# Will this change to a Trainium2 kernel pass its check?

The kernel runs 3 model parts in a row (swinl, fnetl, tinyllama) on the 8 cores of one Trainium2 chip. It is written with Tile and Bass and kept as a source tree under src/, which a build step joins into one file. The check builds it, runs it in the instruction-level simulator with the race detector on, and compares the outputs with a reference. The source before the change passes.

## The change

~~~diff
--- a/src/common/exchange.py
+++ b/src/common/exchange.py
@@ -46,4 +46,6 @@
     def settle(self):
         for arm in self.net.tc.SwitchCoreId([ENG.Pool], n=128):
             self.cc.wait_inc(self.sem("sent"), self.sent[arm.logical % CORES], block_collective=True)
+            if arm.logical % CORES:
+                self.cc.wait_inc(self.sem("pl"), 2 * self.gains[f"j{arm.logical % CORES}"], block_collective=True)
 
--- a/src/schedule.py
+++ b/src/schedule.py
@@ -16,7 +16,7 @@
 from src.tinyllama.run import llama
 STAGES = ["s_load", "s_qkv", "s_attn", "s_proj", "s_up", "s_down", "s_out",
           "f_mix", "f_norm", "f_up", "f_down", "f_end", "t_norm", "t_up", "t_down", "t_end"]
-EXCHANGES = ["att", "h2", "part0", "part1", "y", "x", "pq0", "pq1", "hc", "hr", "fc", "fr", "tn", "tx", "fy", "tp", "ty"]
+EXCHANGES = ["att", "h2", "part0", "part1", "y", "x", "pq0", "pq1", "hc", "hr", "fc", "fr", "tn", "tx", "fy", "tp", "ty"] + [f"{a}{r}" for a in "jk" for r in range(1, 8)] + ["pl"]
 def make_plan(vec):
     plan = Plan(STAGES)
     plan_consts(plan, STAGES[0], STAGES[-1])
--- a/src/swinl/plan.py
+++ b/src/swinl/plan.py
@@ -41,5 +41,8 @@
     for n in range(2):
         plan.add(f"s_part_in{n}", [P, c.HALF], BF, first, "s_down")
     plan.add("s_y_all", [P, 8, c.D], BF, first, "t_end")
-    return ["s_att_in", "s_h2_in", "s_part_in0", "s_part_in1", "s_y_all"]
+    for x in "jk":
+        for r in range(1, 8):
+            plan.add(f"s_probe_{x}{r}", [P, 32], BF, first, "t_end")
+    return [f"s_probe_{x}{r}" for x in "jk" for r in range(1, 8)] + ["s_att_in", "s_h2_in", "s_part_in0", "s_part_in1", "s_y_all"]
 
--- a/src/swinl/run.py
+++ b/src/swinl/run.py
@@ -23,6 +23,20 @@
     s_qkv.norm_in(net)
     first.turn(net)
     build_flip(net)
+from concourse.replica_groups import get_cc_xor_peer_info
+def probe(net, x, src, order):
+    for i in order:
+        for arm in net.tc.SwitchCoreId([ENG.Pool], n=128):
+            rank = arm.logical % 8
+            if rank == i:
+                peer = get_cc_xor_peer_info(arm.logical, rank)
+                net.ex.cc.remote_dma(net[f"s_probe_{x}{i}"][:], src, remote_sem=net.ex.sem(f"{x}{i}"), local_sem=net.ex.sem("pl"), pid=peer.peer_pid,
+                                   routing_id=peer.peer_routing_id, dma_engine_mask=peer.peer_dma_mask)
+                net.ex.gains[f"{x}{i}"] = peer.peer_dma_mask.bit_count()
+    for i in order:
+        for arm in net.tc.SwitchCoreId([ENG.Pool], n=128):
+            if arm.logical % 8 == 0:
+                net.ex.cc.wait_inc(net.ex.sem(f"{x}{i}"), net.ex.gains[f"{x}{i}"], block_collective=True)
 def swin(net, stream):
     ex = net.ex
     _, early, late, last = net.vec.groups
@@ -56,6 +70,7 @@
     attend.soften(net, 1, 3)
     sent = s_proj.peer_tokens(net)
     ex.swap("att", net["s_att_in"][:], net["s_att"][:])
+    probe(net, "j", net["flip"][:, 0:32], (1, 4, 5, 2, 3, 6, 7))
     stream.issue("fnet", f_load.load_mix(net) + f_load.load_mlp(net), gate=sent)
     preload(net, ACT.Gelu_apprx_tanh)
     for g in (2, 3):
@@ -77,6 +92,7 @@
     for n in range(2):
         s_mlp.partial(net, n)
         ex.swap(f"part{n}", net[f"s_part_in{n}"][:], net[f"s_part{n}"][:])
+    probe(net, "k", net["flip"][:, 0:32], (1, 4, 5, 2, 3, 6, 7))
     s_mlp.own(net, 1, slice(0, 8))
     s_mlp.finish(net, 0)
     s_mlp.own(net, 1, slice(8, None))
~~~

## Review

The change adds probe transfers "j" and "k" and a wait on the semaphore "pl" in settle. The first question is how the exchange class in src/common/exchange.py counts increments and sets gains and sent.

~~~text
$ cat -n src/common/exchange.py | sed -n '1,60p'
1	from concourse.replica_groups import get_cc_xor_peer_info
2	from src.common.base import CORES, ENG, GROUPS
3	class Exchange:
4	    def __init__(self, net, names, buffers):
5	        self.net, self.slot = net, {n: i for i, n in enumerate([*names, "sent"])}
6	        self.held = net.tc.collective(replica_groups=GROUPS, sems=len(self.slot), shared_outs=[b[:] for b in buffers])
7	        self.cc = self.held.__enter__()
8	        self.gains = {}
9	        self.sent = dict.fromkeys(range(CORES), 0)
10	        self.from_others = 3 * 16 + 4 * 8
11	    def close(self):
12	        self.held.__exit__(None, None, None)
13	    def sem(self, name):
14	        return self.cc.sems[self.slot[name]]
15	    def gather(self, name, every, mine):
16	        return self.cc.remote_dma_broadcast_einops(every, mine, remote_sem=self.sem(name), repeat="R p f -> S p R f")
17	    def gather_rows(self, name, every, mine):
18	        return self.cc.remote_dma_broadcast_einops(every, mine, remote_sem=self.sem(name), repeat="R p f -> S (R p) f")
19	    def turn(self, name, got, sent):
20	        return self.cc.remote_dma_broadcast_einops(got, sent, remote_sem=self.sem(name), rearrange="R P S F -> S P R F")
21	    def wait(self, name, count, *buffers, block=False):
22	        return self.cc.wait_inc(self.sem(name), count, acquire=list(buffers), block_collective=block)
23	    def send_pieces(self, name, pieces_of, to):
24	        gains = {}
25	        for arm in self.net.tc.SwitchCoreId([ENG.Pool], n=128):
26	            rank = arm.logical % CORES
27	            pieces = pieces_of(rank)
28	            if not pieces:
29	                continue
30	            target = to(rank) if callable(to) else to
31	            peer = get_cc_xor_peer_info(arm.logical, rank ^ target)
32	            for dst, src in pieces:
33	                self.cc.remote_dma(dst, src, remote_sem=self.sem(name), local_sem=self.sem("sent"), pid=peer.peer_pid,
34	                                   routing_id=peer.peer_routing_id, dma_engine_mask=peer.peer_dma_mask)
35	            gains[rank] = len(pieces) * peer.peer_dma_mask.bit_count()
36	        self.gains[name] = self.gains.get(name, 0) + sum(gains.values())
37	        for rank, n in gains.items():
38	            self.sent[rank] += n
39	    def swap(self, name, dst, src):
40	        self.send_pieces(name, lambda r: [(dst, src)], lambda r: r ^ 1)
41	        self.wait(name, 16, dst)
42	    def ended(self, *sources):
43	        (count,) = set(self.sent.values())
44	        self.cc.wait_inc(self.sem("sent"), count, acquire_for_writing=list(sources), block_collective=True)
45	        self.sent = dict.fromkeys(self.sent, 0)
46	    def settle(self):
47	        for arm in self.net.tc.SwitchCoreId([ENG.Pool], n=128):
48	            self.cc.wait_inc(self.sem("sent"), self.sent[arm.logical % CORES], block_collective=True)
~~~

exchange.py lines 5 and 6 give each listed name one semaphore plus "sent", and settle at lines 46 to 48 is a Pool wait per core. The next question is where settle, ended, EXCHANGES, gains and the flip tile are used across src/.

~~~text
$ grep -rnE 'settle\(|ended\(|EXCHANGES|\.gains|"flip"|build_flip|Exchange\(|part_in|shared_outs' src
src/swinl/mlp.py:28:    add_peer(net, f"s_part_in{n}", n, stop=True)
src/swinl/plan.py:42:        plan.add(f"s_part_in{n}", [P, c.HALF], BF, first, "s_down")
src/swinl/plan.py:44:    return ["s_att_in", "s_h2_in", "s_part_in0", "s_part_in1", "s_y_all"]
src/swinl/run.py:3:from src.common.consts import build_first, build_flip, build_rest, build_zeros
src/swinl/run.py:25:    build_flip(net)
src/swinl/run.py:79:        ex.swap(f"part{n}", net[f"s_part_in{n}"][:], net[f"s_part{n}"][:])
src/swinl/attend.py:15:        nc.tensor.matmul(out[:, s, :], net["flip"][:], bias, start=s % 2 == 0, stop=False, skip_group_check=True)
src/schedule.py:19:EXCHANGES = ["att", "h2", "part0", "part1", "y", "x", "pq0", "pq1", "hc", "hr", "fc", "fr", "tn", "tx", "fy", "tp", "ty"]
src/schedule.py:36:        net.ex = ex = Exchange(net, EXCHANGES, [net.tile(n) for n in received])
src/common/consts.py:8:    plan.add("flip", [P, P], BF, first, last)
src/common/consts.py:18:def build_flip(net):
src/common/consts.py:19:    nc, flip = net.nc, net.tile("flip")
src/common/exchange.py:6:        self.held = net.tc.collective(replica_groups=GROUPS, sems=len(self.slot), shared_outs=[b[:] for b in buffers])
src/common/exchange.py:8:        self.gains = {}
src/common/exchange.py:36:        self.gains[name] = self.gains.get(name, 0) + sum(gains.values())
src/common/exchange.py:42:    def ended(self, *sources):
src/common/exchange.py:46:    def settle(self):
src/tinyllama/run.py:22:    ex.settle()
src/tinyllama/run.py:24:        ex.wait("y", ex.gains["y"], net["s_y_all"][:])
src/tinyllama/run.py:26:        ex.wait("fy", ex.gains["fy"], net["f_rows_r"][:])
src/tinyllama/run.py:28:        ex.wait("ty", ex.gains["ty"], rows[:])
src/fnetl/run.py:13:    ex.ended(*(net[n][:] for n in ("s_att", "s_h2T", "s_part0", "s_part1")))
~~~

The question is what stands before and after each inserted probe in src/swinl/run.py.

~~~text
$ cat -n src/swinl/run.py | sed -n '1,80p'
1	from src.common.banks import ALL_BANKS
2	from src.common.base import ACT, ENG
3	from src.common.consts import build_first, build_flip, build_rest, build_zeros
4	from src.common.filler import warm
5	from src.common.tables import preload
6	from src.fnetl import load as f_load
7	from src.swinl import attend, config as s_config, load as s_load, mlp as s_mlp, proj as s_proj, qkv as s_qkv
8	from src.tinyllama import config as t_config, load as t_load
9	def start(net, stream):
10	    first, early, late, _ = net.vec.groups
11	    qkv = s_load.load_qkv(net)
12	    build_zeros(net)
13	    net.read_core([ENG.PE, ENG.DVE, ENG.Pool])
14	    stream.issue("first", s_load.load_x(net) + qkv[:1] + early.loads(net) + qkv[1:])
15	    preload(net, ACT.Exp)
16	    stream.issue("bias", first.loads(net) + s_load.load_bias(net, 0) + s_load.load_bias(net, 1), queue=net.nc.scalar)
17	    build_first(net)
18	    for name, n in (("s_bo", s_config.D), ("s_bd", s_config.D), ("t_got", 8 * t_config.OUT)):
19	        s_load.clear(net, name, n)
20	    stream.issue("attention", s_load.load_wo(net) + s_load.load_rows(net) + late.loads(net))
21	    stream.issue("mlp", s_load.load_mlp(net))
22	    warm(net, 11)
23	    s_qkv.norm_in(net)
24	    first.turn(net)
25	    build_flip(net)
26	def swin(net, stream):
27	    ex = net.ex
28	    _, early, late, last = net.vec.groups
29	    dve, act = net.nc.vector.tensor_copy, net.nc.scalar.copy
30	    s_qkv.turn_in(net)
31	    s_load.spread_bias(net, 0, 2, act, slice(0, 4))
32	    s_qkv.project_q(net, 0, lambda: early.turn(net))
33	    s_load.spread_bias(net, 0, 1, dve)
34	    s_qkv.project_q(net, 1)
35	    s_load.spread_bias(net, 0, 2, dve, slice(4, 8))
36	    s_load.spread_bias(net, 0, 3, dve)
37	    s_qkv.project_k(net, 0)
38	    s_qkv.project_k(net, 1)
39	    s_load.spread_bias(net, 1, 2, act)
40	    s_qkv.project_k(net, 2)
41	    s_load.spread_bias(net, 1, 3, act)
42	    s_qkv.project_v(net, 0)
43	    s_load.spread_bias(net, 1, 1, dve)
44	    build_rest(net)
45	    net.banks.use(s_config.ATTEND_BANKS)
46	    attend.soften(net, 0, 0)
47	    s_qkv.project_q(net, 2)
48	    attend.soften(net, 0, 1)
49	    s_qkv.project_v(net, 1)
50	    attend.soften(net, 0, 2)
51	    stream.issue("cos", f_load.load_rows(net) + last.loads(net))
52	    for g, later in enumerate([(0, 3), (1, 0), (1, 1), (1, 2)]):
53	        attend.turn(net, 0, g, g == 1)
54	        attend.soften(net, *later)
55	    attend.mix(net, 0, lambda: attend.turn(net, 1, 0, True), lambda: attend.turn(net, 1, 1))
56	    attend.soften(net, 1, 3)
57	    sent = s_proj.peer_tokens(net)
58	    ex.swap("att", net["s_att_in"][:], net["s_att"][:])
59	    stream.issue("fnet", f_load.load_mix(net) + f_load.load_mlp(net), gate=sent)
60	    preload(net, ACT.Gelu_apprx_tanh)
61	    for g in (2, 3):
62	        attend.turn(net, 1, g)
63	    attend.mix(net, 1, lambda: s_proj.open_x1(net), lambda: [s_proj.add_peer(net, "s_att_in", n, False) for n in range(2)])
64	    net.banks.use([b for b in ALL_BANKS if b not in s_config.X1_BANKS])
65	    stream.issue("gate", t_load.load_gate(net) + t_load.load_up(net)[:2])
66	    late.turn(net)
67	    s_proj.own_tokens(net)
68	    warm(net, 12)
69	    s_proj.norm_mid(net)
70	    warm(net, 2)
71	    ex.swap("h2", net["s_h2_in"][:], net["s_h2T"][:])
72	    s_mlp.up(net, 1)
73	    s_mlp.own(net, 0)
74	    last.turn(net)
75	    net.nc.gpsimd.memset(net.tile("f_mix0")[:], 0.0)
76	    s_mlp.up(net, 0)
77	    for n in range(2):
78	        s_mlp.partial(net, n)
79	        ex.swap(f"part{n}", net[f"s_part_in{n}"][:], net[f"s_part{n}"][:])
80	    s_mlp.own(net, 1, slice(0, 8))
~~~

The plan receives fourteen new buffers of 32 columns. The question is how src/schedule.py builds the plan, passes EXCHANGES and sets the stages.

~~~text
$ cat -n src/schedule.py | sed -n '1,80p'
1	from src.common.arena import Plan
2	from src.common.consts import plan_consts
3	from src.common.exchange import Exchange
4	from src.common.net import Net
5	from src.common.pipeline import Pipeline
6	from src.common.stream import Stream
7	from src.common.vectors import Vectors, VectorSet
8	from src.fnetl import config as f_config
9	from src.fnetl.plan import plan_fnetl, receive_fnetl
10	from src.fnetl.run import fnet
11	from src.swinl import config as s_config
12	from src.swinl.plan import plan_swinl, receive_swinl
13	from src.swinl.run import start, swin
14	from src.tinyllama import config as t_config
15	from src.tinyllama.plan import plan_tinyllama, receive_tinyllama
16	from src.tinyllama.run import llama
17	STAGES = ["s_load", "s_qkv", "s_attn", "s_proj", "s_up", "s_down", "s_out",
18	          "f_mix", "f_norm", "f_up", "f_down", "f_end", "t_norm", "t_up", "t_down", "t_end"]
19	EXCHANGES = ["att", "h2", "part0", "part1", "y", "x", "pq0", "pq1", "hc", "hr", "fc", "fr", "tn", "tx", "fy", "tp", "ty"]
20	def make_plan(vec):
21	    plan = Plan(STAGES)
22	    plan_consts(plan, STAGES[0], STAGES[-1])
23	    vec.plan(plan, STAGES[0], STAGES[-1])
24	    for add in (plan_swinl, plan_fnetl, plan_tinyllama):
25	        add(plan)
26	    received = [name for add in (receive_swinl, receive_fnetl, receive_tinyllama) for name in add(plan, STAGES[0])]
27	    return plan, received
28	def run(tc, ins, outs):
29	    vec = VectorSet(Vectors("vf", **s_config.FIRST), Vectors("va", **s_config.EARLY), Vectors("vb", **s_config.LATE), Vectors("vc", tile=f_config.VECTORS + t_config.VECTORS))
30	    plan, received = make_plan(vec)
31	    with tc.manual_schedule():
32	        net = Net(tc, ins, outs, plan)
33	        net.vec = vec
34	        stream, net.pipeline = Stream(net), Pipeline(net)
35	        start(net, stream)
36	        net.ex = ex = Exchange(net, EXCHANGES, [net.tile(n) for n in received])
37	        swin(net, stream)
38	        fnet(net, stream)
39	        llama(net, stream)
40	        ex.close()
41	        net.close()
~~~

run.py puts probe "j" after the swap at line 58 and probe "k" after the swaps at lines 77 to 79; schedule.py passes 17 names, plus "sent". The question is where the library defines collective, its semaphores, remote_dma and wait_inc.

~~~text
$ grep -rnE 'def (collective|remote_dma|wait_inc|SwitchCoreId|get_cc_xor_peer_info|remote_dma_broadcast_einops|alloc_sem|alloc_semaphore)|block_collective' lib/concourse
(library or docs, not printed)
~~~

schedule.py imports Plan from src/common/arena.py. The question is how that file places the buffers and what its limit is.

~~~text
$ cat -n src/common/arena.py | sed -n '1,80p'
1	from src.common.base import elems, size_of
2	SBUF_BYTES = 207 * 1024
3	ALIGN = 64
4	class Plan:
5	    def __init__(self, stages):
6	        self.order = {s: i for i, s in enumerate(stages)}
7	        self.entries = {}
8	    def add(self, name, shape, dtype, born, dies, at=None):
9	        assert name not in self.entries, name
10	        need = -(-elems(shape) * size_of(dtype) // ALIGN) * ALIGN
11	        self.entries[name] = dict(name=name, shape=shape, dtype=dtype, need=need,
12	                                  born=self.order[born], dies=self.order[dies], at=at)
13	    def place(self):
14	        placed = []
15	        todo = sorted(self.entries.values(), key=lambda e: (e["at"] is None, -(e["dies"] - e["born"]) * e["need"], e["name"]))
16	        for e in todo:
17	            busy = sorted((f["at"], f["at"] + f["need"]) for f in placed if f["born"] <= e["dies"] and e["born"] <= f["dies"])
18	            if e["at"] is None:
19	                at = 0
20	                for lo, hi in busy:
21	                    if at + e["need"] <= lo:
22	                        break
23	                    at = max(at, hi)
24	                e["at"] = at
25	            assert e["at"] + e["need"] <= SBUF_BYTES, f"{e['name']} does not fit: {e['at']} + {e['need']}"
26	            placed.append(e)
27	        return max(e["at"] + e["need"] for e in placed)
28	class Arena:
29	    def __init__(self, tc, plan):
30	        self.plan = plan
31	        self.top = plan.place()
32	        self.held = tc.tile_pool(name="arena", bufs=1)
33	        self.pool = self.held.__enter__()
34	    def tile(self, name):
35	        e = self.plan.entries[name]
36	        return self.pool.tile(list(e["shape"]), e["dtype"], name=name, tag=name, offset=e["at"])
37	    def close(self):
38	        self.held.__exit__(None, None, None)
~~~

arena.py line 25 asserts a limit of 207 * 1024 bytes. The total of the arena is still open: 14 buffers of 64 bytes add 896 bytes a partition from s_load to t_end. The wait rules are open too, which lib/concourse/tile.py states from line 607. The question is what an executed or announced wait promises on a slot and on an open send.

~~~text
$ cat -n lib/concourse/tile.py | sed -n '600,679p'
(library or docs, not printed)
~~~

The same class goes on with the executed wait and its count from line 680. The question is how wait_inc clears, subtracts or accumulates a count.

~~~text
$ cat -n lib/concourse/tile.py | sed -n '680,759p'
(library or docs, not printed)
~~~

lib/concourse/tile.py shows that totals may differ between the arms of SwitchCoreId, that joins pad to the largest, and that local slots need an executed wait before a rebase. The slot limits are tied to the collective's opening. The question is what lib/concourse/tile.py lines 2266 on allow for sems and for shared_outs.

~~~text
$ cat -n lib/concourse/tile.py | sed -n '2266,2345p'
(library or docs, not printed)
~~~

lib/concourse/tile.py caps sems at NUM_COLLECTIVE_SEM_LANES, and 17 + 15 names + "sent" makes 33. The earlier grep put the callers of settle in src/tinyllama/run.py. The question is which waits and stages follow settle at line 22.

~~~text
$ cat -n src/tinyllama/run.py | sed -n '1,40p'
1	from itertools import chain
2	from src.common.filler import warm, weave
3	from src.fnetl import norm as f_norm
4	from src.fnetl.run import hand_over
5	from src.swinl import mlp as s_mlp
6	from src.tinyllama import config as t_config, mlp as t_mlp
7	def down_steps(net):
8	    t, got, part = t_config.T, net["t_got"], net.tile("t_part")
9	    for s in t_config.SLOTS:
10	        t_mlp.down(net, s)
11	        net.ex.send_pieces("tp", lambda r: [(got[:t, r, :], part[:t, s, :])] if r != s else [], s)
12	        yield 0
13	def llama(net, stream):
14	    ex = net.ex
15	    t_mlp.apply_gain(net)
16	    weave(chain(t_mlp.hidden(net), down_steps(net)), hand_over(net, stream))
17	    t, got, rows = t_config.T, net["t_got"], net["t_y_all"]
18	    ex.wait("tp", ex.from_others, got[:])
19	    warm(net, 10)
20	    t_mlp.finish(net)
21	    ex.send_pieces("ty", lambda r: [(rows[:t, r, :], rows[:t, 0, :])] if r else [], 0)
22	    ex.settle()
23	    with net.tc.If(net.pid == 0):
24	        ex.wait("y", ex.gains["y"], net["s_y_all"][:])
25	        s_mlp.store(net)
26	        ex.wait("fy", ex.gains["fy"], net["f_rows_r"][:])
27	        f_norm.store(net)
28	        ex.wait("ty", ex.gains["ty"], rows[:])
29	        t_mlp.store(net)
~~~

The build of flip was placed by grep at src/common/consts.py line 18. The question is which engine writes flip and whether anything rewrites it.

~~~text
$ cat -n src/common/consts.py | sed -n '1,60p'
1	from concourse.masks import make_identity
2	from src.common.base import ALU, BF, F32, P
3	from src.common.filler import plan_filler
4	def plan_consts(plan, first, last):
5	    plan.add("ident", [P, P], BF, first, last)
6	    plan_filler(plan, first, last)
7	    plan.add("act_scratch", [P, 16], F32, first, last)
8	    plan.add("flip", [P, P], BF, first, last)
9	    plan.add("ones_row", [P, P], BF, first, last)
10	    plan.add("minus_half", [P, 8], F32, first, last)
11	    plan.add("mean_bf", [P, P], BF, first, last)
12	    plan.add("ident_f32", [P, P], F32, first, last)
13	def build_zeros(net):
14	    net.nc.vector.memset(net.tile("zeros")[:], 0.0)
15	def build_first(net):
16	    net.nc.gpsimd.memset(net.tile("minus_half")[:], -0.5)
17	    make_identity(net.nc, net.tile("ident")[:])
18	def build_flip(net):
19	    nc, flip = net.nc, net.tile("flip")
20	    nc.gpsimd.memset(flip[:], 0.0)
21	    nc.gpsimd.affine_select(out=flip[:], in_=flip[:], compare_op=ALU.not_equal, fill=1.0, base=1 - P,
22	                            pattern=[[1, P]], channel_multiplier=1)
23	def build_rest(net):
24	    nc = net.nc
25	    nc.gpsimd.memset(net.tile("ones_row")[:], 1.0)
26	    nc.gpsimd.memset(net.tile("mean_bf")[:], 1.0 / 1024)
27	    make_identity(nc, net.tile("ident_f32")[:])
~~~

Only Pool writes flip, in consts.py lines 20 to 22, by the read lines. tile.py lines 655 to 665 say that Bacc refuses a schedule in which a rebase comes ahead of the executed wait for a local slot's sends, the one of the next run excepted, and "pl" stays open from the probes to settle. The question is whether src/ has an If, Switch, loop, critical section or rebase between those points.

~~~text
$ grep -rnE 'tc\.If|tc\.Switch|For_i|tile_critical|rebase|remote_dma|wait_inc|def send_stage|GROUPS =|priority' src
src/swinl/attend.py:5:GROUPS = [[(0, 0), (1, 0), (0, 1), (1, 1)], [(0, 2), (1, 2), (0, 3), (1, 3)], [(2, 0), (2, 1)], [(2, 2), (2, 3)]]
src/common/base.py:5:GROUPS = [list(range(CORES))]
src/common/stream.py:13:            with tc.tile_critical(name=f"load_{name}_{lo}", done=done):
src/common/exchange.py:16:        return self.cc.remote_dma_broadcast_einops(every, mine, remote_sem=self.sem(name), repeat="R p f -> S p R f")
src/common/exchange.py:18:        return self.cc.remote_dma_broadcast_einops(every, mine, remote_sem=self.sem(name), repeat="R p f -> S (R p) f")
src/common/exchange.py:20:        return self.cc.remote_dma_broadcast_einops(got, sent, remote_sem=self.sem(name), rearrange="R P S F -> S P R F")
src/common/exchange.py:22:        return self.cc.wait_inc(self.sem(name), count, acquire=list(buffers), block_collective=block)
src/common/exchange.py:25:        for arm in self.net.tc.SwitchCoreId([ENG.Pool], n=128):
src/common/exchange.py:33:                self.cc.remote_dma(dst, src, remote_sem=self.sem(name), local_sem=self.sem("sent"), pid=peer.peer_pid,
src/common/exchange.py:44:        self.cc.wait_inc(self.sem("sent"), count, acquire_for_writing=list(sources), block_collective=True)
src/common/exchange.py:47:        for arm in self.net.tc.SwitchCoreId([ENG.Pool], n=128):
src/common/exchange.py:48:            self.cc.wait_inc(self.sem("sent"), self.sent[arm.logical % CORES], block_collective=True)
src/common/pipeline.py:9:        with tc.tile_critical(name=name, done=done):
src/tinyllama/run.py:23:    with net.tc.If(net.pid == 0):
~~~

src/tinyllama/run.py showed no send after settle; the full arena sum was not worked out, and the cap on slots was not shown as a number. The question is whether the changed kernel passes with those two points open.

## Verdict

1. The change makes each core of rank 1 to 7 send 32 columns of flip to rank 0 twice, and makes rank 0 wait for each. The old code had neither transfers nor waits here.
2. Data race: Pool writes flip in consts.py lines 20 to 22, before the sends; the lines read show no later write. Each destination is its own tile, live from s_load to t_end (the change to src/swinl/plan.py), and the changed lines read none.
3. Semaphore race: every j or k slot has one sender, and its count is the bit count of the same mask. "pl" collects two sends per rank, and settle waits for 2 * gains, the whole total.
4. Deadlock: rank 0 waits after its own swap sends, and the inserted sends of ranks 1 to 7 wait for no probe. Joins pad the counts of other arms (tile.py), but no later wait on j or k follows in the change.
5. Refusal: a rebase between the probe sends and the wait on "pl" in settle would be refused. The grep over src/ shows one tc.If, after settle, and it sends nothing in the lines read. Critical sections in stream.py and pipeline.py were not opened.
6. Open: 17 + 15 names + "sent" are 33 slots against NUM_COLLECTIVE_SEM_LANES, whose value was not shown; and 14 * 64 = 896 bytes more against 207 * 1024, not summed. Both likely fit. The slot cap weighs most.

Forecast: passes.

## The check

~~~text
tile_stack_swinl_fnetl_tinyllama.py: 40 modules, 1327 lines
Relative error of output 0 in the simulator: 4.279e-03
Relative error of output 1 in the simulator: 5.290e-03
Relative error of output 2 in the simulator: 6.780e-03
1 passed
~~~

## What the pass rests on

The changed kernel passed, so the 33 slots and the 896 added bytes both fit, which the lines read had left open. The question is whether the safety rests on one arrival slot for each sender.

Each send of a probe round raises a slot of its own at rank 0, so each of the seven waits of that rank can be met by one sender alone. With one slot for the whole round, seven cores that nothing orders raise the same semaphore, while rank 0 waits in steps for the partial sums in the order 1, 4, 5, 2, 3, 6, 7. A step can then be met by the increments of another rank, so the race detector should report a semaphore race, although the final total and the outputs stay right.

~~~diff
--- a/src/swinl/run.py
+++ b/src/swinl/run.py
@@ -30,13 +30,13 @@
             rank = arm.logical % 8
             if rank == i:
                 peer = get_cc_xor_peer_info(arm.logical, rank)
-                net.ex.cc.remote_dma(net[f"s_probe_{x}{i}"][:], src, remote_sem=net.ex.sem(f"{x}{i}"), local_sem=net.ex.sem("pl"), pid=peer.peer_pid,
+                net.ex.cc.remote_dma(net[f"s_probe_{x}{i}"][:], src, remote_sem=net.ex.sem(f"{x}1"), local_sem=net.ex.sem("pl"), pid=peer.peer_pid,
                                    routing_id=peer.peer_routing_id, dma_engine_mask=peer.peer_dma_mask)
                 net.ex.gains[f"{x}{i}"] = peer.peer_dma_mask.bit_count()
     for i in order:
         for arm in net.tc.SwitchCoreId([ENG.Pool], n=128):
             if arm.logical % 8 == 0:
-                net.ex.cc.wait_inc(net.ex.sem(f"{x}{i}"), net.ex.gains[f"{x}{i}"], block_collective=True)
+                net.ex.cc.wait_inc(net.ex.sem(f"{x}1"), net.ex.gains[f"{x}{i}"], block_collective=True)
 def swin(net, stream):
     ex = net.ex
     _, early, late, last = net.vec.groups
~~~

The build should succeed, and the run should stop with SemaphoreRace on Pool of worker 1, likely at a wait of the first probe round on the slot j1 that several senders now raise.

~~~text
tile_stack_swinl_fnetl_tinyllama.py: 40 modules, 1327 lines
E   concourse.bass_interp.WorkerRaceCondition: Worker process crashed during simulation: 1 (exit code 1)
E   Worker 1 raised bass_rust.SemaphoreRace: Pool (I-9099) waits for semaphore $132 collective_17_88 >= 16, which can be met by core 4 (I-742) (incremented it to 8), core 2 (I-776) (incremented it to 24) and also by core 6 (I-810) (incremented it to 72), core 7 (I-827) (incremented it to 80): on hardware the wait may pass after either.
1 failed
~~~

## Why

In the changed src/swinl/run.py, each rank from 1 to 7 sends to its own tile, such as s_probe_j1, and raises its own slot, such as j1. Rank 0 therefore waits on each slot for one sender's count. The broken run bears this out for the slots. With all seven sends of a round on one slot, worker 1 raised SemaphoreRace: its Pool wait for 16 could be met by increments of cores 4 and 2, and also by those of cores 6 and 7. The runs do not isolate the separate tiles, the "pl" wait in settle of src/common/exchange.py, or the send order. In these runs, stepwise waits on a slot shared by seven senders failed, while one slot per probe sender held, as did one wait for the whole count on the shared slot "tp" in src/tinyllama/run.py.

Read before the verdict: src/common/exchange.py:1-60, src/swinl/run.py:1-80, src/schedule.py:1-80, src/common/arena.py:1-80, lib/concourse/tile.py:600-679, lib/concourse/tile.py:680-759, lib/concourse/tile.py:2266-2345, src/tinyllama/run.py:1-40, src/common/consts.py:1-60.
